# Will this change to a Trainium2 kernel pass its check?

The kernel runs 3 model parts in a row (whispe, codegen350, persimmon) on the 8 cores of one Trainium2 chip. It is written with Tile and Bass and kept as a source tree under src/, which a build step joins into one file. The check builds it, runs it in the instruction-level simulator with the race detector on, and compares the outputs with a reference. The source before the change passes.

## The change

~~~diff
--- a/src/whispe/norm_a.py
+++ b/src/whispe/norm_a.py
@@ -4,7 +4,7 @@
 from src.whispe.config import TILES
 PER = BLOCK // P
 BANKS = ((4, 5), (6, 7))
-ON_ACT = (1, 3)
+ON_ACT = (1, 3, 5)
 FIRST, NEXT = 3.3, 0.85
 def load(kit):
     x = kit.ins["whispe_x"]
~~~

## Review

The diff adds 5 to ON_ACT in src/whispe/norm_a.py, beside BANKS, FIRST and NEXT. This look asks where ON_ACT, BANKS, FIRST and NEXT and the module norm_a are used across src/, so that the code whose engine changes for index 5 can be found.

~~~text
$ grep -rnE 'ON_ACT|BANKS|\bFIRST\b|\bNEXT\b|norm_a' src
src/schedule.py:12:FIRST, LAST = STAGES[0], STAGES[-1]
src/schedule.py:14:    *consts.bufs({"early": (FIRST, plan.OUT), "late": (plan.FFN, plan2.ENTER)}, FIRST, LAST),
src/schedule.py:15:    *vecs.bufs("vecs1", FIRST, FIRST),
src/schedule.py:16:    *vecs.bufs("vecs2", FIRST, LAST),
src/schedule.py:17:    Buf("warm.act", (P, 1), F32, FIRST, LAST),
src/schedule.py:18:    Buf("y0", (config.ROWS + 1, WIDTH), BF16, FIRST, LAST),
src/schedule.py:20:    Buf("y1", (config2.ROWS + 1, config3.IN), BF16, FIRST, LAST),
src/schedule.py:26:        bufs = SHARED + stream.bufs(loads, FIRST) + plan.BUFS + plan2.BUFS + plan3.BUFS
src/whispe/norm_a.py:6:BANKS = ((4, 5), (6, 7))
src/whispe/norm_a.py:7:ON_ACT = (1, 3)
src/whispe/norm_a.py:8:FIRST, NEXT = 3.3, 0.85
src/whispe/norm_a.py:25:        norm, x, n, at, rank = self.norm, self.x[:], self.n[:], FIRST + NEXT * self.t, self.t
src/whispe/norm_a.py:26:        if self.t in ON_ACT:
src/whispe/norm_a.py:46:            self.ps = [self.kit.ps("whispe.turn", [b], (P, 4, BLOCK), dtype=BF16) for b in BANKS[self.j % 2]]
src/whispe/begin.py:4:from src.whispe import attend, norm_a, out_proj, qkv
src/whispe/begin.py:10:    norm_a.load(kit)
src/whispe/begin.py:26:        block = norm_a.Block(kit, j)
src/persimmon/down.py:5:BANKS = (4, 5, 6, 7)
src/persimmon/down.py:12:    sums = [kit.ps("persimmon.down", BANKS, (P, COLS)) for _ in range(2)]
src/persimmon/flow.py:2:from src.codegen350.flow_dims import FIRST, LAST
src/persimmon/flow.py:15:        finish2.send(kit, FIRST, channel)
src/persimmon/flow.py:16:        finish2.store(kit, FIRST)
src/persimmon/enter.py:3:from src.codegen350.flow_dims import FIRST
src/persimmon/enter.py:8:LO, HI = FIRST * OWN, (FIRST + 1) * OWN
src/persimmon/enter.py:27:        totals = self.totals = [Op(PE, pe(*[COLS] * 3), lambda i=i: finish2.run(self.kit, FIRST, i, RINGS[i]), [got], rank, pool=POOLS[i]) for i in range(2)]
src/persimmon/enter.py:34:        keeps = [Op(DVE if i else ACT, dve(COLS) if i else act(COLS), lambda i=i: finish2.keep(self.kit, FIRST, i), centers, rank + 1, frees=[totals[i]]) for i in range(2)]
src/persimmon/up.py:5:BANKS = (0, 1, 2, 3)
src/persimmon/up.py:12:    ps = [kit.ps("persimmon.up", [b], (P, BLOCK)) for b in BANKS]
src/persimmon/finish.py:4:BANKS, HALF_COLS = (0, 2), COLS // 2
src/persimmon/finish.py:17:        live.sum3 = [kit.ps("persimmon.sum", [b], (P, HALF_COLS)) for b in BANKS]
src/codegen350/down.py:3:from src.codegen350.up import BANKS as UP
src/codegen350/flow.py:4:from src.codegen350.flow_dims import FIRST, LAST
src/codegen350/flow.py:21:    turns = {j: Turn(kit, j) for j in (FIRST, LAST)}
src/codegen350/flow.py:22:    out = turns[FIRST].ops(0, 0.0) + turns[LAST].ops(0, LATER)
src/codegen350/flow.py:33:    for j, rank in ((FIRST, 0.5), (LAST, 0.7)):
src/codegen350/flow.py:38:    out += queries[FIRST].ops(0.6, turns[FIRST].puts) + queries[LAST].ops(20, turns[LAST].puts, 0.2)
src/codegen350/flow.py:39:    out += ups[FIRST].ops(3, 0.0, (), (), turns[FIRST].puts)
src/codegen350/flow.py:40:    out += blocks[FIRST].ops(1, summed, seen + queries[FIRST].puts, ups[FIRST].gelus)
src/codegen350/flow.py:41:    out += downs[FIRST].ops(8, 0.0, ups[FIRST].gelus, [blocks[FIRST].last])
src/codegen350/flow.py:42:    out += enter.ops(12, downs[FIRST].sent)
(47 lines in all)
~~~

ON_ACT is tested once, at line 26 of norm_a.py, against self.t, and Block is built at line 26 of begin.py; the listing stopped at 40 of 47 lines. This look asks what lines 25 onward of norm_a.py do differently for a tile in ON_ACT, and which tiles they read and write.

~~~text
$ cat -n src/whispe/norm_a.py | sed -n '1,75p'
1	from src.common.dims import ACTF, ALU, BF16, BLOCK, KT, P, WIDTH
2	from src.common.norms import Norm, halves
3	from src.common.planner import ACT, DVE, PE, POOL, Op, act, dve
4	from src.whispe.config import TILES
5	PER = BLOCK // P
6	BANKS = ((4, 5), (6, 7))
7	ON_ACT = (1, 3)
8	FIRST, NEXT = 3.3, 0.85
9	def load(kit):
10	    x = kit.ins["whispe_x"]
11	    kit.live.x = [kit.sb("whispe.x") for _ in range(TILES)]
12	    for t, tile in enumerate(kit.live.x):
13	        kit.stream.fetch(tile, [(tile[:], x[t * P : (t + 1) * P, :])], kit.nc.sync)
14	    kit.live.h = kit.sb("whispe.h")
15	class Tile:
16	    def __init__(self, kit, t, block):
17	        self.kit, self.t, self.block, self.x = kit, t, block, kit.live.x[t]
18	        self.norm, self.n = Norm(kit, "whispe.ln", 0, P), kit.sb("whispe.n")
19	    def flip(self):
20	        t = self.t % PER
21	        for k in range(KT):
22	            out = self.block.banks()[k // 4][:, k % 4, t * P : (t + 1) * P]
23	            self.kit.nc.tensor.transpose(out, self.n[:, k * P : (k + 1) * P], self.kit.consts.eye)
24	    def ops(self):
25	        norm, x, n, at, rank = self.norm, self.x[:], self.n[:], FIRST + NEXT * self.t, self.t
26	        if self.t in ON_ACT:
27	            a = Op(ACT, act(WIDTH), lambda: norm.total(x, n), [], rank, ready=at)
28	            b = Op(POOL, 0.2, lambda: norm.center_sum(WIDTH), [a], rank)
29	            c = Op(ACT, act(WIDTH), lambda: norm.squares(x, n), [b], rank)
30	            d = Op(POOL, 0.3, lambda: norm.spread(WIDTH), [c], rank)
31	            out, last, center = [a, b, c, d], d, Op(ACT, act(WIDTH), lambda: norm.center_act(n, x), [], rank)
32	        else:
33	            last = Op(DVE, 1.55, lambda: norm.stats(halves(x)), [], rank, ready=at)
34	            out, center = [last], Op(DVE, 0.5, lambda: norm.center(n, x), [], rank)
35	        root = Op(POOL, 0.75, norm.root, [last], rank)
36	        center.after = [root]
37	        self.root = root
38	        self.flipped = Op(PE, 0.9, self.flip, [center], rank)
39	        return out + [root, center, self.flipped]
40	class Block:
41	    def __init__(self, kit, j):
42	        self.kit, self.j, self.ps = kit, j, None
43	        self.tiles = [Tile(kit, t, self) for t in range(PER * j, PER * (j + 1))]
44	    def banks(self):
45	        if not self.ps:
46	            self.ps = [self.kit.ps("whispe.turn", [b], (P, 4, BLOCK), dtype=BF16) for b in BANKS[self.j % 2]]
47	        return self.ps
48	    def put(self, k):
49	        nc, out = self.kit.nc, self.kit.live.h[:, k, self.j * BLOCK : (self.j + 1) * BLOCK]
50	        src, g, b = self.ps[k // 4][:, k % 4, :], self.kit.vecs.col("whispe_g_a", k), self.kit.vecs.col("whispe_b_a", k)
51	        if k // 4:
52	            nc.vector.tensor_scalar(out, src, g, b, ALU.mult, ALU.add)
53	        else:
54	            nc.scalar.activation(out, src, ACTF.Identity, bias=b, scale=g)
55	    def ops(self, needs):
56	        out = [op for t in self.tiles for op in t.ops()]
57	        flips = [t.flipped for t in self.tiles]
58	        self.roots = [t.root for t in self.tiles]
59	        self.puts = [Op(DVE if k // 4 else ACT, dve(BLOCK) if k // 4 else act(BLOCK), lambda k=k: self.put(k), flips + needs, PER * self.j + 1) for k in range(KT)]
60	        return out + self.puts
~~~

Lines 26-36 show that tile 5 leaves norm.stats and norm.center on DVE for total, squares and center_act on ACT, with center_sum and spread on POOL; n is now written by total and squares too. This look asks what each of these Norm methods reads, writes, and allocates, following the import at line 2.

~~~text
$ cat -n src/common/norms.py | sed -n '1,75p'
1	from src.common.dims import ACTF, ALU, COLS, EPS
2	def halves(x):
3	    return [x[:, c : c + COLS] for c in range(0, x.shape[1], COLS)]
4	class Norm:
5	    def __init__(self, kit, name, lo, hi):
6	        self.kit, self.lo, self.hi = kit, lo, hi
7	        self.raw, self.mv = kit.sb(name + ".raw"), kit.sb(name + ".mv")
8	        self.mean, self.var, self.eps, self.neg, self.rstd, self.shift = (self.mv[lo:hi, i : i + 1] for i in range(6))
9	    def stats(self, parts):
10	        for c, part in enumerate(parts):
11	            self.part(c, part)
12	        self.whole()
13	    def part(self, c, x):
14	        self.kit.nc.vector.bn_stats(self.raw[self.lo : self.hi, c, :], x)
15	    def whole(self):
16	        nc, rows = self.kit.nc, slice(self.lo, self.hi)
17	        nc.vector.bn_aggr(self.mv[rows, 0:2], self.raw[rows])
18	        nc.vector.tensor_scalar(self.eps, self.var, EPS, None, ALU.add)
19	    def total(self, x, junk):
20	        self.kit.nc.scalar.activation(junk, x, ACTF.Identity, accum_out=self.mean)
21	    def center_sum(self, n):
22	        self.kit.nc.gpsimd.tensor_scalar(self.neg, self.mean, -1.0 / n, None, ALU.mult)
23	    def squares(self, x, junk):
24	        self.kit.nc.scalar.activation(junk, x, ACTF.Square, bias=self.neg, accum_out=self.var)
25	    def spread(self, n):
26	        self.kit.nc.gpsimd.tensor_scalar(self.eps, self.var, 1.0 / n, EPS, ALU.mult, ALU.add)
27	        self.kit.nc.gpsimd.tensor_scalar(self.mean, self.neg, -1.0, None, ALU.mult)
28	    def root(self):
29	        nc = self.kit.nc
30	        nc.gpsimd.tensor_tensor(self.rstd, self.eps, self.kit.consts.power[self.lo : self.hi, :], ALU.pow)
31	        nc.gpsimd.tensor_scalar(self.shift, self.mean, self.rstd, -1.0, ALU.mult, ALU.mult)
32	    def center(self, out, x):
33	        self.kit.nc.vector.tensor_scalar(out, x, self.mean, self.rstd, ALU.subtract, ALU.mult)
34	    def center_act(self, out, x):
35	        self.kit.nc.scalar.activation(out, x, ACTF.Identity, bias=self.shift, scale=self.rstd)
~~~

Lines 19-35 show total and squares writing junk, which is n, with mean and var accumulated in mv; the DVE path alone writes raw. Norm takes raw and mv from kit.sb by name. This look asks how many buffers whispe.n, whispe.ln, whispe.x, whispe.h and whispe.turn have.

~~~text
$ grep -rnE 'whispe\.(n|ln|x|h|turn)\b|"n"|def sb|def ps|TILES|bufs=' src
src/common/kit.py:15:    def sb(self, name):
src/common/kit.py:17:    def ps(self, name, banks, shape, **kw):
src/common/arena.py:46:        self.sbuf = stack.enter_context(self.tc.sbuf_pool(name="arena", bufs=1))
src/common/arena.py:47:        self.psum = stack.enter_context(self.tc.psum_pool(name="banks", bufs=1))
src/whispe/config.py:6:TILES = TOKENS // P
src/whispe/norm_a.py:4:from src.whispe.config import TILES
src/whispe/norm_a.py:11:    kit.live.x = [kit.sb("whispe.x") for _ in range(TILES)]
src/whispe/norm_a.py:14:    kit.live.h = kit.sb("whispe.h")
src/whispe/norm_a.py:18:        self.norm, self.n = Norm(kit, "whispe.ln", 0, P), kit.sb("whispe.n")
src/whispe/norm_a.py:46:            self.ps = [self.kit.ps("whispe.turn", [b], (P, 4, BLOCK), dtype=BF16) for b in BANKS[self.j % 2]]
src/whispe/plan.py:4:from src.whispe.config import ROWS, TILES, TOKENS
src/whispe/plan.py:8:    Buf("whispe.x", (P, WIDTH), BF16, BEGIN, BEGIN, TILES),
src/whispe/plan.py:9:    Buf("whispe.n", (P, WIDTH), BF16, BEGIN, BEGIN, 4),
src/whispe/plan.py:10:    Buf("whispe.ln.raw", (P, 2, 6), F32, BEGIN, BEGIN, TILES),
src/whispe/plan.py:11:    Buf("whispe.ln.mv", (P, 6), F32, BEGIN, BEGIN, TILES),
src/whispe/plan.py:12:    Buf("whispe.h", (P, KT, TOKENS), BF16, BEGIN, BEGIN),
src/whispe/plan.py:15:    Buf("whispe.v", (P, TILES, 2, PITCH), BF16, BEGIN, BEGIN),
src/whispe/finish.py:3:from src.whispe.config import ROWS, TILES
src/whispe/finish.py:16:    for t in range(TILES):
src/whispe/begin.py:5:from src.whispe.config import BLOCKS, TILES
src/whispe/begin.py:36:    for t in range(TILES):
src/codegen350/angles.py:1:from src.codegen350.config import TILES, TOKENS
src/codegen350/angles.py:14:        for a in range(TILES):
src/codegen350/config.py:6:TILES = TOKENS // P
src/codegen350/plan.py:1:from src.codegen350.config import BLOCKS, HT, ROWS, TILES, TOKENS
src/codegen350/plan.py:13:    Buf("codegen350.all", (P, TILES, WIDTH), BF16, "whispe.ffn", RUN),
src/codegen350/plan.py:15:    Buf("codegen350.angles", (P, 2, TILES, ROT // 2), BF16, "whispe.begin", EARLY),
src/codegen350/plan.py:22:    Buf("codegen350.v", (P, TILES, 2, PITCH), BF16, "whispe.ffn", RUN),
src/codegen350/finish.py:1:from src.codegen350.config import ROWS, TILES
src/codegen350/finish.py:25:    for t in range(TILES // 2 * j, TILES // 2 * (j + 1)):
~~~

The count is in src/whispe/plan.py: line 9 gives whispe.n 4 buffers, while lines 8, 10 and 11 give x, raw and mv TILES. Tile 5 may so reuse a slot of n, now from total, before the mean is known. This look asks how begin.py, line 26, creates the blocks and orders their ops.

~~~text
$ cat -n src/whispe/begin.py | sed -n '1,60p'
1	from src.codegen350 import angles
2	from src.common import planner, softmax
3	from src.common.planner import PE, POOL, Op
4	from src.whispe import attend, norm_a, out_proj, qkv
5	from src.whispe.config import BLOCKS, TILES
6	AHEAD = 11
7	def loads(kit, rest):
8	    nc = kit.nc
9	    out_proj.begin(kit)
10	    norm_a.load(kit)
11	    kit.stream.pump(1)
12	    b_v = kit.live.b_v = kit.sb("whispe.b_v")
13	    kit.stream.fetch(b_v, [(b_v[:], kit.ins["whispe_b_v"][:].partition_broadcast(128))], nc.sync)
14	    kit.stream.pump(2)
15	    kit.consts.load(kit, "early")
16	    rest.load(nc.sync)
17	    angles.load(kit, nc.sync)
18	    kit.stream.pump(2)
19	    out_proj.load(kit)
20	    kit.stream.pump(AHEAD - 4)
21	def run(kit, first, channel):
22	    softmax.operands(kit, "whispe", kit.nc.vector.memset)
23	    ops = [Op(PE, 0.4, lambda: first.turn(0), ready=5.0, rank=1.5)]
24	    queries, keys, values = [], [], []
25	    for j in range(BLOCKS):
26	        block = norm_a.Block(kit, j)
27	        ops += block.ops(ops[:1])
28	        mine, q, k, v = qkv.block(kit, j, block.puts)
29	        ops += mine
30	        queries.append(q)
31	        keys += k
32	        values += v
33	        roots = block.roots
34	    ones = Op(POOL, 1.6, lambda: softmax.ones(kit, kit.nc.gpsimd.memset), list(roots), 25)
35	    ops.append(ones)
36	    for t in range(TILES):
37	        ops.append(Op(POOL, 1.1 if t else 6.0, lambda t=t: out_proj.own_rows(kit, t), [ones], 30))
38	    keys.append(ones)
39	    planner.emit(ops + attend.ops(kit, channel, queries, keys, values), attend.SHAPE.pools())
~~~

The listing of kit.sb at src/common/kit.py line 15 and the pools at src/common/arena.py lines 46-47 did not show how repeated names take slots. This look asks in arena.py which slot the fifth and later whispe.n take.

~~~text
$ cat -n src/common/arena.py | sed -n '1,80p'
1	from dataclasses import dataclass
2	from math import prod
3	from src.common.dims import BANK, BF16, F32
4	LIMIT = 207 * 1024
5	@dataclass(frozen=True)
6	class Buf:
7	    name: str
8	    shape: tuple
9	    dtype: object
10	    first: str
11	    last: str
12	    count: int = 1
13	    @property
14	    def bytes(self):
15	        size = prod(self.shape[1:]) * (2 if self.dtype is BF16 else 4)
16	        return -(-size // 32) * 32
17	def plan(bufs, stages):
18	    at = {s: i for i, s in enumerate(stages)}
19	    slots = [(b, i) for b in bufs for i in range(b.count)]
20	    slots.sort(key=lambda x: (-(at[x[0].last] - at[x[0].first] + 1) * x[0].bytes, x[0].name, x[1]))
21	    placed, out = [], {}
22	    for b, i in slots:
23	        lo, hi = at[b.first], at[b.last]
24	        assert lo <= hi, b
25	        taken = sorted((o, o + n) for o, n, l, h in placed if l <= hi and lo <= h)
26	        off = 0
27	        for s, e in taken:
28	            if off + b.bytes <= s:
29	                break
30	            off = max(off, e)
31	        placed.append((off, b.bytes, lo, hi))
32	        out[b.name, i] = off
33	    top = max(o + n for o, n, _, _ in placed)
34	    assert top <= LIMIT, f"the plan needs {top} bytes per partition"
35	    return out
36	class Arena:
37	    def __init__(self, tc, bufs, stages):
38	        self.bufs = {b.name: b for b in bufs}
39	        assert len(self.bufs) == len(bufs)
40	        self.offsets = plan(bufs, stages)
41	        self.at = {s: i for i, s in enumerate(stages)}
42	        self.now = 0
43	        self.turn = {}
44	        self.tc = tc
45	    def open(self, stack):
46	        self.sbuf = stack.enter_context(self.tc.sbuf_pool(name="arena", bufs=1))
47	        self.psum = stack.enter_context(self.tc.psum_pool(name="banks", bufs=1))
48	        return self
49	    def stage(self, name):
50	        assert self.at[name] >= self.now
51	        self.now = self.at[name]
52	    def take(self, name):
53	        b = self.bufs[name]
54	        assert self.at[b.first] <= self.now <= self.at[b.last], f"{name} is not planned for stage {self.now}"
55	        n = self.turn[name] = self.turn.get(name, -1) + 1
56	        return self.sbuf.tile(list(b.shape), b.dtype, name=f"{name}_{n}".replace(".", "_"), offset=self.offsets[name, n % b.count])
57	    def bank(self, name, index, shape, dtype=F32):
58	        n = self.turn[name] = self.turn.get(name, -1) + 1
59	        return self.psum.tile(list(shape), dtype, name=f"{name}_{n}".replace(".", "_"), offset=index * BANK)
60	    def turn_of(self, name, banks, shape, dtype=F32):
61	        n = self.turn.get(name, -1) + 1
62	        return self.bank(name, banks[n % len(banks)], shape, dtype)
~~~

Arena.take, lines 52-56, gives tile t slot t % 4 of n: tile 5 shares the bytes of tile 1. begin.py lines 25-39 take the tiles before planner.emit runs. This look asks which functions in src/common/planner.py, named by begin.py line 2, choose the order and connect tiles that share bytes.

~~~text
$ grep -rnE . src/common/planner.py
1:from collections import defaultdict
2:from dataclasses import dataclass, field
3:PE, ACT, DVE, POOL, SP, NET = "PE", "ACT", "DVE", "POOL", "SP", "NET"
4:HOP = 0.08
5:TABLE = 1.3
6:def pe(*columns):
7:    return sum(n / 1950 + 0.01 for n in columns)
8:def act(n, count=1):
9:    return count * (0.2 + n * 0.00083)
10:def dve(n, count=1):
11:    return count * (0.08 + n * 0.00104)
12:def net(megabytes):
13:    return 3.5 + 3 * megabytes
14:@dataclass(eq=False)
15:class Op:
16:    engine: str
17:    cost: float
18:    emit: object
19:    after: list = field(default_factory=list)
20:    rank: float = 0.0
21:    patience: float = 0.0
22:    pool: str = None
23:    frees: list = field(default_factory=list)
24:    ready: float = 0.0
25:    behind: list = field(default_factory=list)
26:def order(ops, pools):
27:    end, begun, busy, takes, freed_by = {}, {}, defaultdict(float), defaultdict(list), {}
28:    for op in ops:
29:        for taker in op.frees:
30:            freed_by[taker] = op
31:    left, out = list(ops), []
32:    def start(op):
33:        if any(a not in end for a in op.after + op.behind):
34:            return None
35:        at = max([busy[op.engine], op.ready] + [begun[a] + 0.01 for a in op.behind] + [end[a] + (HOP if a.engine != op.engine else 0.0) for a in op.after])
36:        if op.pool and len(takes[op.pool]) >= pools[op.pool]:
37:            last = freed_by[takes[op.pool][-pools[op.pool]]]
38:            if last not in end:
39:                return None
40:            at = max(at, end[last] + HOP)
(59 lines in all)
~~~

The call order of takes is known from begin.py lines 25-26, but not what the library does with two tiles at one explicit offset. This look asks where lib/concourse/ handles the offset argument of a pool's tile and overlap or release between tiles, which arena.py line 56 depends on.

~~~text
$ grep -rnE 'offset: *(int|Optional)|overlap|def release|released|def tile\(|evict' lib/concourse
(library or docs, not printed)
~~~

Lines 26-40 of planner.py give order's start estimate from after, behind, ready, busy and pools, with no term for tile slots; the lib grep pointed to tile_rust.pyi lines 75-220 for offset and release. This look asks how lines 41-59 select and emit among ready ops.

~~~text
$ cat -n src/common/planner.py | sed -n '41,59p'
41	        return at
42	    while left:
43	        starts = [(at + op.patience, op.rank, at, i) for i, op in enumerate(left) if (at := start(op)) is not None]
44	        assert starts, "the stage's work waits for itself"
45	        _, _, at, i = min(starts)
46	        op = left.pop(i)
47	        begun[op], end[op] = at, at + op.cost
48	        busy[op.engine] = end[op]
49	        if op.pool:
50	            takes[op.pool].append(op)
51	        out.append((at, op))
52	    out.sort(key=lambda x: x[0])
53	    return out, max(end.values())
54	def emit(ops, pools):
55	    ordered, length = order(ops, pools)
56	    for _, op in ordered:
57	        op.emit()
58	    print("PLAN", len(ops), round(length, 2))
59	    return length
~~~

That planner listing did not show slots waited for, so what two n tiles on the same bytes wait for is left to the library. The grep named tile_rust.pyi lines 111-128 and 174. This look asks what those lines say of a tile at an explicit offset whose bytes an earlier tile holds.

~~~text
$ cat -n lib/concourse/tile_rust.pyi | sed -n '104,180p'
(library or docs, not printed)
~~~

The planner takes the least start plus patience, then rank; tile slots are no term (lines 33-56). The stub lines 111-128 only typed offset, so ordering of shared bytes stays open. Total of tile 5 may precede center_act of tile 1 on ACT. This look asks what docs/ say of tiles placed by offset and waiting for release.

~~~text
$ grep -rnE 'offset=|explicit offset|same (bytes|offset|slot|address)|earlier tile|previous tile|older tile|tile.*(deadlock|cycle)|releas.*tile' docs
(library or docs, not printed)
~~~

Page 02-tile.md, lines 48 and 246, makes the first write of a tile placed with offset= wait for the last use of those written before it on the same bytes and ties a release to every accessor. Total of tile 5 so needs flip of tile 1. This look asks whether src/ fixes the emitted order, by manual_schedule, and what WIDTH, BLOCK and TOKENS are.

~~~text
$ grep -rnE 'manual_schedule|priority|TileContext|^[A-Z_, ]*\b(WIDTH|COLS|BLOCK|TOKENS|KT)\b[A-Z_, ]* = |BLOCKS = ' src
src/schedule.py:29:        with tc.manual_schedule(engines=ENGINES):
src/common/dims.py:5:BLOCK = 256
src/common/dims.py:8:WIDTH = 1024
src/common/dims.py:9:KT = WIDTH // P
src/common/dims.py:11:COLS = 512
src/whispe/config.py:3:TOKENS = 768
src/whispe/config.py:4:BLOCKS = TOKENS // BLOCK
src/codegen350/config.py:3:TOKENS = 512
src/codegen350/config.py:4:BLOCKS = TOKENS // BLOCK
~~~

Line 29 of schedule.py shows manual_schedule; dims.py gives WIDTH 1024, so act(WIDTH) is 0.2 + 1024 x 0.00083 = 1.05, and BLOCK 256; config.py gives TOKENS 768; P was not printed and is likely 128, giving 6 tiles. The planner then likely puts total of tile 5 at 9.00, before center_act of tile 1, which root would let start from 9.16. The question left is whether the shared slot of n closes a cycle.

## Verdict

1. Tile 5 moves from stats and center on DVE to total, squares and center_act on ACT (norm_a.py 26-34). Its first write of n is now total, ready at 3.3 + 5 x 0.85 = 7.55, without predecessors. Before, it was center, after root.
2. plan.py 9 and arena.py 52-56 put n of tile 5 in slot 5 % 4 = 1, the bytes of tile 1. raw and mv have TILES buffers, so their slots are not shared among tiles.
3. planner.py 33-46 ignores slots. Total of tile 3 runs 5.85-6.90 on ACT, squares of tile 1 6.90-7.95, squares of tile 3 7.95-9.00. On POOL, spread of tile 1 runs 8.03-8.33 and root 8.33-9.08, so center_act of tile 1 can start at 9.16. Total of tile 5 can start at 9.00 and goes first. Ops of qkv and attend were not read; likely they do not intervene this early.
4. Tile makes the first write of tile 5's n wait for the users of tile 1's n, written earlier (02-tile.md 48, 246). The last user is flip on PE, after center_act of tile 1 (norm_a.py 38), which stands behind total of tile 5 on ACT.
5. manual_schedule (schedule.py 29) likely keeps that order, so the cycle is not undone. If it were only ordered by bytes, wrong values would be possible; that stays open. Deadlock weighs most.

Forecast: deadlock.

## The check

~~~text
tile_stack_whispe_codegen350_persimmon.py: 47 modules, 1694 lines
E   concourse.bass_interp.DeadlockException: Deadlock detected!
E   Tile ring0_1_1015 (needed by I-4318, InstRemoteWaitInc from src/common/stream.py:27) is waiting for a slot of tag 'offset=90112 bytes=8192 bufs=1 align_bytes=32' of pool 'arena' (bufs=1); all of that tag's slots are held by ring0_0_152.
E   Tile whispe_n_5_324 (needed by I-387, InstActivation from src/common/norms.py:20) is waiting for a slot of tag 'offset=116736 bytes=2048 bufs=1 align_bytes=32' of pool 'arena' (bufs=1); all of that tag's slots are held by whispe_n_1_312.
E   If the tiles on a line above must be live at the same time, raise bufs= for their tag or give some of them another tag.
E   If tiles on the same bytes must be live at the same time, give one of them other bytes, for example with offset= or a larger ring window.
Core 0 deadlocked waiting for tile slot ring0_1_1015 (space=SB, bytes=1048576, tag=Some("offset=90112 bytes=8192 bufs=1 align_bytes=32_arena_95")) in I-4318
Core 0 deadlocked waiting for tile slot whispe_n_5_324 (space=SB, bytes=262144, tag=Some("offset=116736 bytes=2048 bufs=1 align_bytes=32_arena_95")) in I-387
(cores stuck: [0]; every core's waits and its program are in check.log)
1 failed
~~~

## Finding the cause

The output confirms the deadlock: whispe_n_5_324 waits in I-387 (norms.py line 20) for the slot held by whispe_n_1_312; the ring0 wait is likely a consequence. A larger count at plan.py line 9 would need space. This look asks what other buffers of the BEGIN stage plan.py lists, and their sizes.

~~~text
$ cat -n src/whispe/plan.py | sed -n '1,50p'
1	from src.common.arena import Buf
2	from src.common.dims import BF16, BLOCK, CORES, F32, KT, P, WIDTH
3	from src.common.heads import PITCH
4	from src.whispe.config import ROWS, TILES, TOKENS
5	STAGES = ["whispe.begin", "whispe.out", "whispe.ffn"]
6	BEGIN, OUT, FFN = STAGES
7	BUFS = [
8	    Buf("whispe.x", (P, WIDTH), BF16, BEGIN, BEGIN, TILES),
9	    Buf("whispe.n", (P, WIDTH), BF16, BEGIN, BEGIN, 4),
10	    Buf("whispe.ln.raw", (P, 2, 6), F32, BEGIN, BEGIN, TILES),
11	    Buf("whispe.ln.mv", (P, 6), F32, BEGIN, BEGIN, TILES),
12	    Buf("whispe.h", (P, KT, TOKENS), BF16, BEGIN, BEGIN),
13	    Buf("whispe.b_v", (P, P), BF16, BEGIN, BEGIN),
14	    *[Buf(f"whispe.{x}{h}", (P, TOKENS), BF16, BEGIN, BEGIN) for x in "qk" for h in range(2)],
15	    Buf("whispe.v", (P, TILES, 2, PITCH), BF16, BEGIN, BEGIN),
16	    Buf("whispe.neg", (P, 2), BF16, BEGIN, BEGIN, 6),
17	    Buf("whispe.max", (P, 2), F32, BEGIN, BEGIN, 12),
18	    Buf("whispe.p", (P, 2, BLOCK), BF16, BEGIN, BEGIN, 9),
19	    Buf("whispe.rec", (P, 4, 1), F32, BEGIN, BEGIN, 4),
20	    Buf("whispe.rows", (P, 2, P), BF16, BEGIN, BEGIN, 3),
21	    Buf("whispe.mixed", (ROWS, CORES, P), BF16, BEGIN, OUT),
22	    Buf("whispe.mix", (P, KT, ROWS), BF16, OUT, OUT),
23	    Buf("whispe.xo", (ROWS + 1, WIDTH), BF16, BEGIN, OUT),
24	    Buf("whispe.hi", (ROWS + 1, WIDTH), BF16, BEGIN, FFN),
25	    Buf("whispe.lo", (ROWS, WIDTH), BF16, BEGIN, FFN),
26	    Buf("whispe.lnm.raw", (ROWS, 2, 6), F32, OUT, OUT),
27	    Buf("whispe.lnm.mv", (ROWS, 6), F32, OUT, OUT),
28	    Buf("whispe.n2", (ROWS, WIDTH), BF16, OUT, OUT),
29	    Buf("whispe.h2", (P, KT, ROWS), BF16, OUT, FFN),
30	    Buf("whispe.hid", (P, 4, ROWS), BF16, FFN, FFN, 3),
31	]
~~~

The third and fourth lines of the output name I-4318 and I-387 as the waiting instructions, but not what stands behind I-387 on its engine. This look asks where check.log names whispe_n_1, whispe_n_5 or I-387, so that the cycle through center_act and flip of tile 1 can be seen.

~~~text
$ grep -rnE 'whispe_n_[15]_|I-387\b|I-4318\b|ring0_0_152' check.log
7:Core 0, ins I-402, InstActivation from src/common/norms.py:35 deadlocked waiting for instruction I-387, InstActivation from src/common/norms.py:20 to start in instruction I-402
8:Core 0, ins I-405, InstTensorScalarPtr from src/common/norms.py:22 deadlocked waiting for instruction I-387, InstActivation from src/common/norms.py:20 to complete in instruction I-405
46:Core 0, ins I-426, InstActivation from src/common/norms.py:24 deadlocked waiting for instruction I-387, InstActivation from src/common/norms.py:20 to complete in instruction I-426
99:Core 0, ins I-441, InstTensorScalarPtr from src/common/norms.py:27 deadlocked waiting for instruction I-387, InstActivation from src/common/norms.py:20 to complete in instruction I-441
1806:Core 0, ins I-921, InstTensorCopy from src/whispe/out_proj.py:33 deadlocked waiting for instruction I-387, InstActivation from src/common/norms.py:20 to start in instruction I-921
1813:Core 0, ins I-922, InstTensorCopy from src/whispe/out_proj.py:33 deadlocked waiting for instruction I-387, InstActivation from src/common/norms.py:20 to start in instruction I-922
1881:Core 0, ins I-951, InstBNStats from src/common/norms.py:14 deadlocked waiting for instruction I-387, InstActivation from src/common/norms.py:20 to start in instruction I-951
1889:Core 0, ins I-953, InstBNStatsAggregate from src/common/norms.py:17 deadlocked waiting for instruction I-387, InstActivation from src/common/norms.py:20 to start in instruction I-953
1995:Core 0, ins I-4319, InstNoOp from src/common/stream.py:27 deadlocked waiting for instruction I-4318, InstRemoteWaitInc from src/common/stream.py:27 to start in instruction I-4319
1997:Core 0, ins I-1017, BassTileCriticalSection from src/common/stream.py:27 deadlocked waiting for instruction I-4318, InstRemoteWaitInc from src/common/stream.py:27 to start in instruction I-1017
1998:Core 0, ins I-1022, InstRemoteWaitInc from src/common/stream.py:27 deadlocked waiting for instruction I-4318, InstRemoteWaitInc from src/common/stream.py:27 to complete in instruction I-1022
2057:Core 0, ins I-1056, InstRemoteDMABroadcastHostgenTriggerAnt from src/common/exchange.py:8 deadlocked waiting for instruction I-387, InstActivation from src/common/norms.py:20 to start in instruction I-1056
2873:Core 0, ins I-1507, InstBNStats from src/common/norms.py:14 deadlocked waiting for instruction I-4318, InstRemoteWaitInc from src/common/stream.py:27 to start in instruction I-1507
2879:Core 0, ins I-1509, InstBNStatsAggregate from src/common/norms.py:17 deadlocked waiting for instruction I-4318, InstRemoteWaitInc from src/common/stream.py:27 to start in instruction I-1509
2890:Core 0, ins I-1513, InstTensorScalarPtr from src/common/norms.py:33 deadlocked waiting for instruction I-4318, InstRemoteWaitInc from src/common/stream.py:27 to start in instruction I-1513
[cut]
~~~

check.log line 7 shows I-402, center_act at norms.py 35, waiting for I-387 to start; the check's output shows I-387 waiting for the slot of whispe_n_1. plan.py 9 gives 2048 bytes per n buffer. This look asks which other buffers in src/ live across whispe.begin, to judge whether more n buffers fit in LIMIT.

~~~text
$ grep -rnE 'Buf\(|STAGES =|stream\.bufs|RING|WINDOW' src
src/schedule.py:11:STAGES = plan.STAGES + plan2.STAGES + plan3.STAGES
src/schedule.py:17:    Buf("warm.act", (P, 1), F32, FIRST, LAST),
src/schedule.py:18:    Buf("y0", (config.ROWS + 1, WIDTH), BF16, FIRST, LAST),
src/schedule.py:19:    Buf("y0all", (config.ROWS, CORES, WIDTH), BF16, plan2.RUN, plan2.RUN),
src/schedule.py:20:    Buf("y1", (config2.ROWS + 1, config3.IN), BF16, FIRST, LAST),
src/schedule.py:21:    Buf("y1all", (config2.ROWS, CORES, WIDTH), BF16, plan3.UP, LAST),
src/schedule.py:26:        bufs = SHARED + stream.bufs(loads, FIRST) + plan.BUFS + plan2.BUFS + plan3.BUFS
src/common/vecs.py:4:    return [Buf(f"{group}.rows", (P, P), BF16, first, first), Buf(f"{group}.cols", (P, P), F32, first, last), Buf(f"{group}.cols16", (P, P), BF16, first, last)]
src/common/stream.py:19:    return [Buf(f"ring{s}", (P, SLOT), BF16, first, loads[s::SLOTS][-1].last) for s in range(SLOTS)]
src/common/consts.py:39:        out += [Buf(f"consts.{group}.raw", (P, _wide(group) + 1), F32, load, cast), Buf(f"consts.{group}", (P, _wide(group)), BF16, load, last)]
src/common/consts.py:40:    out += [Buf("eye", (P, P), BF16, first, last), Buf("ones", (P, COLS), BF16, first, last)]
src/common/consts.py:41:    return out + [Buf("rest", (P, 1), F32, spans["late"][1], last), Buf("power", (P, 1), F32, first, last)]
src/whispe/plan.py:5:STAGES = ["whispe.begin", "whispe.out", "whispe.ffn"]
src/whispe/plan.py:8:    Buf("whispe.x", (P, WIDTH), BF16, BEGIN, BEGIN, TILES),
src/whispe/plan.py:9:    Buf("whispe.n", (P, WIDTH), BF16, BEGIN, BEGIN, 4),
src/whispe/plan.py:10:    Buf("whispe.ln.raw", (P, 2, 6), F32, BEGIN, BEGIN, TILES),
src/whispe/plan.py:11:    Buf("whispe.ln.mv", (P, 6), F32, BEGIN, BEGIN, TILES),
src/whispe/plan.py:12:    Buf("whispe.h", (P, KT, TOKENS), BF16, BEGIN, BEGIN),
src/whispe/plan.py:13:    Buf("whispe.b_v", (P, P), BF16, BEGIN, BEGIN),
src/whispe/plan.py:14:    *[Buf(f"whispe.{x}{h}", (P, TOKENS), BF16, BEGIN, BEGIN) for x in "qk" for h in range(2)],
src/whispe/plan.py:15:    Buf("whispe.v", (P, TILES, 2, PITCH), BF16, BEGIN, BEGIN),
src/whispe/plan.py:16:    Buf("whispe.neg", (P, 2), BF16, BEGIN, BEGIN, 6),
src/whispe/plan.py:17:    Buf("whispe.max", (P, 2), F32, BEGIN, BEGIN, 12),
src/whispe/plan.py:18:    Buf("whispe.p", (P, 2, BLOCK), BF16, BEGIN, BEGIN, 9),
src/whispe/plan.py:19:    Buf("whispe.rec", (P, 4, 1), F32, BEGIN, BEGIN, 4),
src/whispe/plan.py:20:    Buf("whispe.rows", (P, 2, P), BF16, BEGIN, BEGIN, 3),
src/whispe/plan.py:21:    Buf("whispe.mixed", (ROWS, CORES, P), BF16, BEGIN, OUT),
src/whispe/plan.py:22:    Buf("whispe.mix", (P, KT, ROWS), BF16, OUT, OUT),
src/whispe/plan.py:23:    Buf("whispe.xo", (ROWS + 1, WIDTH), BF16, BEGIN, OUT),
src/whispe/plan.py:24:    Buf("whispe.hi", (ROWS + 1, WIDTH), BF16, BEGIN, FFN),
src/whispe/plan.py:25:    Buf("whispe.lo", (ROWS, WIDTH), BF16, BEGIN, FFN),
src/whispe/plan.py:26:    Buf("whispe.lnm.raw", (ROWS, 2, 6), F32, OUT, OUT),
src/whispe/plan.py:27:    Buf("whispe.lnm.mv", (ROWS, 6), F32, OUT, OUT),
src/whispe/plan.py:28:    Buf("whispe.n2", (ROWS, WIDTH), BF16, OUT, OUT),
src/whispe/plan.py:29:    Buf("whispe.h2", (P, KT, ROWS), BF16, OUT, FFN),
src/whispe/plan.py:30:    Buf("whispe.hid", (P, 4, ROWS), BF16, FFN, FFN, 3),
src/persimmon/plan.py:4:STAGES = ["persimmon.up", "persimmon.down"]
src/persimmon/plan.py:8:    Buf("persimmon.half", (P, COLS), F32, BEFORE, BEFORE, 4),
src/persimmon/plan.py:9:    Buf("persimmon.w", (P, KT, HIDDEN), BF16, BEFORE, UP),
src/persimmon/plan.py:10:    Buf("persimmon.bias", (P, HT), F32, BEFORE, UP),
(79 lines in all)
~~~

The waits on I-387 in check.log are clear, but the grep gave no placement of the buffers around offset 116736. This look asks how schedule.py, whose lines 12-26 build the list of buffers, sets the stages and the shared buffers.

~~~text
$ cat -n src/schedule.py | sed -n '1,45p'
1	from contextlib import ExitStack
2	from concourse import mybir
3	from src.codegen350 import config as config2, flow as flow2, plan as plan2
4	from src.common import consts, stream, vecs
5	from src.common.arena import Buf
6	from src.common.dims import BF16, CORES, F32, P, WIDTH
7	from src.common.kit import Kit
8	from src.persimmon import config as config3, flow as flow3, plan as plan3
9	from src.whispe import begin, config, flow, plan
10	ENGINES = {mybir.EngineType.SP, mybir.EngineType.PE, mybir.EngineType.Activation, mybir.EngineType.DVE, mybir.EngineType.Pool}
11	STAGES = plan.STAGES + plan2.STAGES + plan3.STAGES
12	FIRST, LAST = STAGES[0], STAGES[-1]
13	SHARED = [
14	    *consts.bufs({"early": (FIRST, plan.OUT), "late": (plan.FFN, plan2.ENTER)}, FIRST, LAST),
15	    *vecs.bufs("vecs1", FIRST, FIRST),
16	    *vecs.bufs("vecs2", FIRST, LAST),
17	    Buf("warm.act", (P, 1), F32, FIRST, LAST),
18	    Buf("y0", (config.ROWS + 1, WIDTH), BF16, FIRST, LAST),
19	    Buf("y0all", (config.ROWS, CORES, WIDTH), BF16, plan2.RUN, plan2.RUN),
20	    Buf("y1", (config2.ROWS + 1, config3.IN), BF16, FIRST, LAST),
21	    Buf("y1all", (config2.ROWS, CORES, WIDTH), BF16, plan3.UP, LAST),
22	]
23	def run(tc, ins, outs):
24	    with ExitStack() as stack:
25	        loads = config.loads(ins) + config2.loads(ins) + config3.loads(ins)
26	        bufs = SHARED + stream.bufs(loads, FIRST) + plan.BUFS + plan2.BUFS + plan3.BUFS
27	        kit = Kit(tc, ins, outs, bufs, STAGES, loads)
28	        kit.arena.open(stack)
29	        with tc.manual_schedule(engines=ENGINES):
30	            everything(kit)
31	def everything(kit):
32	    groups = [vecs.Vecs(kit, "vecs1", config.FIRST_COLUMNS), vecs.Vecs(kit, "vecs2", config.COLUMNS + config2.COLUMNS + config3.COLUMNS)]
33	    kit.vecs = vecs.Groups(groups)
34	    groups[0].load(kit.nc.scalar)
35	    kit.consts = consts.Consts(kit)
36	    begin.loads(kit, groups[1])
37	    flow.attention(kit, groups)
38	    flow.mlp(kit)
39	    flow2.run(kit)
40	    flow3.run(kit)
~~~

Every stage sits in one plan with LIMIT 207 x 1024 = 211968 bytes, and whispe.n lies in BEGIN alone; the listing stopped at 40 of 79 lines, so the sum is not known. This look asks which offsets of 150000 bytes or more check.log prints for waiting tiles, as a mark of the plan's top.

~~~text
$ grep -rnE 'offset=(1[5-9][0-9]{4}|2[0-9]{5}) ' check.log
1:INFO:   [tile-dce] test_tile_stack_whispe_codegen350_persimmon: removed unused tile 'whispe_ln_raw_1' (IR name 'whispe_ln_raw_1_310', tag 'offset=190848 bytes=64 bufs=1 align_bytes=32_arena_95', space SB): no instruction reads or writes it
2:INFO:   [tile-dce] test_tile_stack_whispe_codegen350_persimmon: removed unused tile 'whispe_ln_raw_3' (IR name 'whispe_ln_raw_3_316', tag 'offset=201312 bytes=64 bufs=1 align_bytes=32_arena_95', space SB): no instruction reads or writes it
3:INFO:   [tile-dce] test_tile_stack_whispe_codegen350_persimmon: removed unused tile 'whispe_ln_raw_5' (IR name 'whispe_ln_raw_5_322', tag 'offset=201440 bytes=64 bufs=1 align_bytes=32_arena_95', space SB): no instruction reads or writes it
22851:INFO     concourse:_compat.py:1108   [tile-dce] test_tile_stack_whispe_codegen350_persimmon: removed unused tile 'whispe_ln_raw_1' (IR name 'whispe_ln_raw_1_310', tag 'offset=190848 bytes=64 bufs=1 align_bytes=32_arena_95', space SB): no instruction reads or writes it
22852:INFO     concourse:_compat.py:1108   [tile-dce] test_tile_stack_whispe_codegen350_persimmon: removed unused tile 'whispe_ln_raw_3' (IR name 'whispe_ln_raw_3_316', tag 'offset=201312 bytes=64 bufs=1 align_bytes=32_arena_95', space SB): no instruction reads or writes it
22853:INFO     concourse:_compat.py:1108   [tile-dce] test_tile_stack_whispe_codegen350_persimmon: removed unused tile 'whispe_ln_raw_5' (IR name 'whispe_ln_raw_5_322', tag 'offset=201440 bytes=64 bufs=1 align_bytes=32_arena_95', space SB): no instruction reads or writes it
~~~

The printed offsets of n and ring0 were 116736 and 90112, which do not bound the top. This look asks which buffers the codegen350 plan keeps from whispe stages.

~~~text
$ grep -rnE 'Buf\(|SLOTS? =|EARLY =|HT =' src/codegen350
src/codegen350/config.py:8:HT = HIDDEN // P
src/codegen350/plan.py:8:EARLY = ENTER
src/codegen350/plan.py:10:    Buf("codegen350.ln.raw", (ROWS, 2, 6), F32, ENTER, ENTER),
src/codegen350/plan.py:11:    Buf("codegen350.ln.mv", (ROWS, 6), F32, ENTER, ENTER),
src/codegen350/plan.py:12:    Buf("codegen350.n", (ROWS, WIDTH), BF16, ENTER, ENTER),
src/codegen350/plan.py:13:    Buf("codegen350.all", (P, TILES, WIDTH), BF16, "whispe.ffn", RUN),
src/codegen350/plan.py:14:    Buf("codegen350.h", (P, KT, TOKENS), BF16, RUN, RUN),
src/codegen350/plan.py:15:    Buf("codegen350.angles", (P, 2, TILES, ROT // 2), BF16, "whispe.begin", EARLY),
src/codegen350/plan.py:16:    Buf("codegen350.turned", (ROT // 2, 2, TOKENS), BF16, EARLY, EARLY),
src/codegen350/plan.py:17:    Buf("codegen350.cos", (P, TOKENS), BF16, EARLY, RUN),
src/codegen350/plan.py:18:    Buf("codegen350.sin", (P, TOKENS), BF16, EARLY, RUN),
src/codegen350/plan.py:19:    Buf("codegen350.byc", (P, TOKENS), BF16, RUN, RUN, 2),
src/codegen350/plan.py:20:    Buf("codegen350.bys", (P, TOKENS), BF16, RUN, RUN, 2),
src/codegen350/plan.py:21:    *[Buf(f"codegen350.{x}{h}", (P, TOKENS), BF16, "whispe.ffn", RUN) for x in "qk" for h in range(2)],
src/codegen350/plan.py:22:    Buf("codegen350.v", (P, TILES, 2, PITCH), BF16, "whispe.ffn", RUN),
src/codegen350/plan.py:23:    Buf("codegen350.neg", (P, 2), BF16, RUN, RUN, 4),
src/codegen350/plan.py:24:    Buf("codegen350.p", (P, 2, BLOCK), BF16, RUN, RUN, 6),
src/codegen350/plan.py:25:    Buf("codegen350.rec", (P, 4, 1), F32, RUN, RUN, 4),
src/codegen350/plan.py:26:    Buf("codegen350.rows", (P, 2, P), BF16, RUN, RUN, 2),
src/codegen350/plan.py:27:    Buf("codegen350.mix", (P, BLOCKS, BLOCK), BF16, RUN, RUN),
src/codegen350/plan.py:28:    Buf("codegen350.hid", (P, HT, BLOCKS, BLOCK), BF16, RUN, RUN),
src/codegen350/plan.py:29:    Buf("codegen350.part", (P, 2, WIDTH), BF16, RUN, RUN, 2),
src/codegen350/plan.py:30:    Buf("codegen350.got", (P, 2, WIDTH), BF16, RUN, RUN, 2),
~~~

The log lines show raw_5 at offset 201440, 64 bytes, so BEGIN likely has room below 211968, though the full top was not shown; the codegen350 list adds one BEGIN buffer, angles, at line 15. This patch is to find out whether a fifth n buffer, which pairs tile 5 with tile 0, removes the cycle and still fits.

The message names whispe_n_5_324, needed by I-387 (total, norms.py 20), waiting for the slot of whispe_n_1_312. Adding 5 to ON_ACT (norm_a.py 7) makes total the first write of n of tile 5. With 4 buffers (plan.py 9), arena.py 56 puts it on slot 5 % 4 = 1, that of tile 1. planner.py does not count slots and likely sets total of tile 5 at 9.00, ahead of center_act of tile 1, which root would let start from 9.16. check.log line 7 shows I-402, a center_act from norms.py 35, waiting for I-387 to start. I-387 waits for the release of tile 1's n, which needs center_act and flip of tile 1, and that center_act stands behind I-387 on ACT: a cycle. The ring0 wait is likely a consequence.

~~~diff
--- a/src/whispe/plan.py
+++ b/src/whispe/plan.py
@@ -6,7 +6,7 @@
 BEGIN, OUT, FFN = STAGES
 BUFS = [
     Buf("whispe.x", (P, WIDTH), BF16, BEGIN, BEGIN, TILES),
-    Buf("whispe.n", (P, WIDTH), BF16, BEGIN, BEGIN, 4),
+    Buf("whispe.n", (P, WIDTH), BF16, BEGIN, BEGIN, 5),
     Buf("whispe.ln.raw", (P, 2, 6), F32, BEGIN, BEGIN, TILES),
     Buf("whispe.ln.mv", (P, 6), F32, BEGIN, BEGIN, TILES),
     Buf("whispe.h", (P, KT, TOKENS), BF16, BEGIN, BEGIN),
~~~

The check likely passes: tile 5 takes slot 5 % 5 = 0 and waits for flip of tile 0, whose center runs on DVE and does not stand behind total of tile 5 on ACT. The plan grows by likely 2048 bytes, within 211968.

~~~text
tile_stack_whispe_codegen350_persimmon.py: 47 modules, 1694 lines
Relative error of output 0 in the simulator: 3.341e-03
Relative error of output 1 in the simulator: 4.815e-03
Relative error of output 2 in the simulator: 5.599e-03
1 passed
~~~

## Why

With 5 in ON_ACT (norm_a.py 7), the first write of tile 5's n is total on ACT instead of center on DVE. Four whispe.n buffers (plan.py 9) put it on the slot of tile 1 (arena.py 55-56), whose n center_act on ACT and flip on PE still had to use. The build deadlocked: I-387 (norms.py 20) waited for the slot held by whispe_n_1_312, while I-402, a center_act (norms.py 35), likely tile 1's, waited for I-387 to start. With five buffers tile 5 shares with tile 0, whose center runs on DVE, and the check passed. The runs do not isolate why ring0_1_1015 also waited. For whispe.n, the build failed where a later tile's first write stood on ACT ahead of a write its slot's earlier tile still needed, and the check passed where none did.

Read before the verdict: src/whispe/norm_a.py:1-75, src/common/norms.py:1-75, src/whispe/begin.py:1-60, src/common/arena.py:1-80, src/common/planner.py:41-59, lib/concourse/tile_rust.pyi:104-180.
